# Will this change to a Trainium2 kernel pass its check?

The kernel runs 3 model parts in a row (eva02, sana, gemma270) on the 8 cores of one Trainium2 chip. It is written with Tile and Bass and kept as a source tree under src/, which a build step joins into one file. The check builds it, runs it in the instruction-level simulator with the race detector on, and compares the outputs with a reference. The source before the change passes.

## The change

~~~diff
--- a/src/common/arena.py
+++ b/src/common/arena.py
@@ -1,7 +1,7 @@
 from concourse import mybir
 F32, BF16 = mybir.dt.float32, mybir.dt.bfloat16
 SLOT, SLOTS = 7168, 14
-SIZES = {"consts": 6656, "rows": 5120, "cache": 34816, "land": 19520, "work": 46272, "ring": SLOTS * SLOT}
+SIZES = {"consts": 6656, "rows": 4480, "cache": 34816, "land": 19744, "work": 46272, "ring": SLOTS * SLOT}
 REGIONS, TOTAL = {}, 0
 for _name, _size in SIZES.items():
     REGIONS[_name] = (TOTAL, _size)
--- a/src/common/env.py
+++ b/src/common/env.py
@@ -14,10 +14,10 @@
         self.vec_a = Vectors(tc, arena, "vec_a", 1856, [("e_" + n, e(n)) for n in ("g_m", "b_m", "g_hid", "b_hid")]
                              + [("g_" + n, g(n)) for n in ("g_a", "g_a2", "g_m", "g_m2", "g_qn", "g_kn")] + [("g_" + n, g(n)[0, :]) for n in ("cos", "sin")])
         self.vec_b = Vectors(tc, arena, "vec_b", 2624, [("s_" + n, s(n)) for n in ("g_a", "b_a", "g_m", "b_m", "b_q", "b_mup")], overlap=True)
-        self.rows = RowBias(tc, arena, "rows", "rows", 0, 2496, [
-            ("e_b_down", 0, 0, e("b_down")), ("s_b_k", 0, 1344, s("b_k")), ("e_b_up", 32, 0, e("b_up")), ("s_b_v", 32, 1344, s("b_v")),
-            ("e_b_o", 64, 0, e("b_o")), ("s_b_o", 64, 1344, s("b_o")), ("e_b_gate", 96, 0, e("b_gate")), ("s_b_mdown", 96, 1344, s("b_mdown"))])
-        self.normed = None
+        self.rows = RowBias(tc, arena, "rows", "rows", 0, 2176, [
+            ("e_b_gate", 0, 0, e("b_gate")), ("s_b_k", 0, 1344, s("b_k")), ("e_b_up", 32, 0, e("b_up")), ("s_b_v", 32, 1344, s("b_v")),
+            ("e_b_o", 64, 0, e("b_o")), ("s_b_o", 64, 1024, s("b_o")), ("e_b_down", 96, 0, e("b_down")), ("s_b_mdown", 96, 1024, s("b_mdown"))])
+        self.normed = self.kv = None
         self.sems, self.norms = {}, {n: scratch(arena, n, 4160 + 256 * i) for i, n in enumerate(NORMS)}
     def sem(self, name):
         if name not in self.sems:
--- a/src/common/exchange.py
+++ b/src/common/exchange.py
@@ -1,7 +1,7 @@
 from concourse import mybir
 from concourse.replica_groups import get_cc_xor_peer_info
 from src.common.ops import GROUPS
-NAMES = ("h0", "h1", "h2", "h3", "mix", "h_mlp", "stats", "part", "states", "h2_s", "part_s", "tokens", "x2", "parts", "y0", "y1", "sent")
+NAMES = ("h0", "h1", "h2", "h3", "mix", "h_mlp", "stats", "part", "h_s", "states", "h2_s", "part_s", "tokens", "x2", "parts", "y0", "y1", "sent")
 PAIR_INC = 16
 class Exchange:
     def __init__(self, tc, cc):
@@ -42,7 +42,7 @@
                     self.cc.wait_inc(self.sem[name], total, acquire=[out])
                 yield core
 def buffers(t):
-    return [t[n][:] for n in ("b0", "b1", "b2", "b3", "own", "h2T_par", "stat_par", "part_in", "every", "h2T_s_par", "part_s_in", "x_in", "x2_all", "parts")]
+    return [t[n][:] for n in ("b0", "b1", "b2", "b3", "own", "h2T_par", "stat_par", "part_in", "hT_s_par", "every", "h2T_s_par", "part_s_in", "x_in", "x2_all", "parts")]
 def opened(tc, t, rows):
     return tc.collective(replica_groups=GROUPS, shared_outs=buffers(t) + [r[:, :] for r in rows], sems=len(NAMES))
 
--- a/src/eva02/plan.py
+++ b/src/eva02/plan.py
@@ -15,7 +15,7 @@
     "bias": ([128, 3], F32, "work", 44032),
     "bias16": ([128, 8], BF16, "work", 44064),
     "x2": ([128, 1024], F32, "work", 0),
-    "h2T": ([128, 8, 128], BF16, "land", 17472),
+    "h2T": ([128, 8, 128], BF16, "land", 17664),
     "silu": ([128, 3, 448], BF16, "work", 6144),
     "hid": ([128, 2, 1344], BF16, "work", 8832),
     "hidT": ([128, 2, 11, 128], BF16, "work", 14208),
--- a/src/gemma270/plan.py
+++ b/src/gemma270/plan.py
@@ -13,7 +13,7 @@
 ]
 def plan():
     out = {"KT": ([128, 2, 2, 2176], BF16, "cache", 17408), "V": ([128, 2, 17, 256], BF16, "cache", 0),
-           "x_in": ([128, 8, 10], BF16, "land", 15712), "x2_all": ([128, 8, 10], F32, "land", 15872), "parts": ([128, 8, 80], BF16, "land", 16192)}
+           "x_in": ([128, 8, 10], BF16, "land", 15904), "x2_all": ([128, 8, 10], F32, "land", 16064), "parts": ([128, 8, 80], BF16, "land", 16384)}
     at = 40192
     for name, shape, dt in SMALL:
         size = 4 if dt == F32 else 2
--- a/src/main.py
+++ b/src/main.py
@@ -6,9 +6,9 @@
 def input_shard_spec():
     spec = {"eva02_x": (PAIR, None), "gemma270_w_down": (ALL, None)}
     spec |= {f"eva02_w_{n}": (None, ALL) for n in "qkv"} | {f"eva02_b_{n}": (ALL,) for n in "qkv"}
-    spec |= {n: (None, PAIR) for n in ("eva02_w_gate", "eva02_w_up", "sana_w_mup")}
+    spec |= {n: (None, PAIR) for n in ("eva02_w_gate", "eva02_w_up", "sana_w_k", "sana_w_v", "sana_w_mup")}
     spec |= {n: (PAIR, None) for n in ("eva02_w_down", "sana_w_mdown")}
-    spec |= {n: (PAIR,) for n in ("eva02_b_gate", "eva02_b_up", "eva02_g_hid", "eva02_b_hid", "sana_b_mup")}
+    spec |= {n: (PAIR,) for n in ("eva02_b_gate", "eva02_b_up", "eva02_g_hid", "eva02_b_hid", "sana_b_k", "sana_b_v", "sana_b_mup")}
     spec |= {f"gemma270_w_{n}": (None, ALL) for n in ("gate", "up")}
     spec |= {f"gemma270_{n}_past": (ALL, None, None, None) for n in "kv"}
     return spec
--- a/src/sana/attend.py
+++ b/src/sana/attend.py
@@ -38,7 +38,11 @@
 def gather_states(env, s, t):
     nc, ar, bd = env.nc, env.arena, t["bd"]
     ps = ar.bank(3)[:, 0:297].rearrange("p (j f) -> p j f", f=33)
-    p = s.pe.sig(accumulate(nc, s, ar.bank(3)[:, 0:297], [(env.consts.ident, t["every"][:, r, :]) for r in range(8)]))
+    for r in (0, 2, 4, 6, 1, 3, 5, 7):
+        for a, b, n in ((0, 0, 165), (64, 64, 132)) if r % 2 == 0 else ((0, 64, 165), (64, 0, 132)):
+            at = (132 if b else 165) if r % 2 else 0
+            v = nc.tensor.matmul(ar.bank(3)[b:b + 64, at:at + n], env.consts.ident[:, a:a + 64], t["every"][:, r, 0:n], start=r == 0, stop=r == 7)
+    p = s.pe.sig(v)
     got = []
     for q in range(4):
         lane = (s.dve, s.act)[q // 2]
--- a/src/sana/config.py
+++ b/src/sana/config.py
@@ -1,6 +1,8 @@
 EPS = 1e-5
 DEN_EPS = 1e-6
 CHUNK = 384
+HEADS = 18
+HALF = 288
 TILES = 9
 HIDDEN = 1440
 HIDDEN_TILES = 12
--- a/src/sana/enter.py
+++ b/src/sana/enter.py
@@ -4,7 +4,7 @@
 from src.common.warm import spin
 from src.eva02.hidden import add_partner, down_own, residual
 from src.gemma270 import cache, hand
-from src.sana.config import CHUNK, EPS, cols
+from src.sana.config import EPS, HALF, HEADS
 def first_norm(env, s, t, last, x2):
     nc, ar, x, xh, v = env.nc, env.arena, t["y"], t["xh_s"], env.vec_b
     norm = RowNorm(env, s, "s_a", EPS)
@@ -15,9 +15,8 @@
     s.hold(s.dve, b, x)
     norm.chunk(x[:, 512:1024], (s.dve, b))
     norm.finish()
-    s.pe.wait(s.dve, a)
-    for n in range(3):
-        env.rows.open(env.consts.ones, ar.bank(n)[:, 0:CHUNK], "s_b_k", cols(n))
+    for n in range(2):
+        env.rows.open(env.consts.ones, ar.bank(n)[:, 0:HALF], "s_b_k", slice(n * HALF, n * HALF + HALF))
     spin(nc, s, ar, 7, env.consts.ident, t["hidT"][:, 0, 0:4, :].rearrange("p a b -> p (a b)"), 6, [])
     s.act.wait(s.dve, a)
     c = s.act.sig(nc.scalar.copy(x[:, 1024:1152], x[:, 0:128]))
@@ -25,64 +24,87 @@
     before = [(s.act, s.act.n), (s.dve, s.dve.n)]
     q = [norm.apply(xh[:, i * 256:i * 256 + 256], x[:, i * 256:i * 256 + 256]) for i in range(4)]
     tiles = [(xh[:, k % 8 * 128:k % 8 * 128 + 128], q[k % 8 // 2], v("s_g_a", k), v("s_b_a", k), t["hT_s"][:, k, :]) for k in range(9)]
-    return Turner(nc, s, ar, env.consts.ident, tiles, [6, 7, 3], before, lanes=(s.act, s.dve))
-def keys_values(env, s, t, turner):
-    nc, ar, c = env.nc, env.arena, env.consts
-    done, banks, h = [], {0: (0, 1, 2), 1: (3, 4, 5)}, turner.got
-    turner.pair(0)
-    turner.pair(1)
+    return Turner(nc, s, ar, env.consts.ident, tiles, [6, 7], before, lanes=(s.act, s.dve))
+def key_value(env, s, t, tile, h, banks, before=()):
+    nc, ar = env.nc, env.arena
+    if env.kv is None:
+        env.kv = [env.stream.take(s) for _ in range(3)]
+    first, rest, last = (w for _, w in env.kv)
     for i, key in enumerate(("s_b_k", "s_b_v")):
-        if i:
-            s.pe.wait(*h[8])
-            for n in range(3):
-                env.rows.open(c.ones, ar.bank(banks[i][n])[:, 0:CHUNK], key, cols(n))
-        for u in range(3):
-            load, w = env.stream.take(s)
-            for k in range(3):
-                if not i and u * 3 + k in (1, 2, 4):
-                    turner.pair({1: 2, 2: 3, 4: 4}[u * 3 + k])
-                s.pe.wait(*h[u * 3 + k])
-                for n in range(3):
-                    v = nc.tensor.matmul(ar.bank(banks[i][n])[:, 0:CHUNK], t["hT_s"][:, u * 3 + k, :], w[:, k, cols(n)], start=False, stop=u * 3 + k == 8)
-                    if u * 3 + k == 8:
-                        done.append(s.pe.sig(v))
-            env.stream.give(s, load, done[-1] if u == 2 else s.pe.sig(v))
-    got = []
-    for n in range(3):
-        s.act.wait(s.pe, done[n])
-        k_read = s.act.sig(nc.scalar.activation(out=t["kk"][:, cols(n)], in_=ar.bank(banks[0][n])[:, 0:CHUNK], func=FN.Relu))
-    for n in range(3):
-        s.dve.wait(s.pe, done[3 + n])
-        out = t["vv"][:, n * 12:n * 12 + 12, 0:32]
-        got.append(s.dve.sig(nc.vector.tensor_copy(out, ar.bank(banks[1][n])[:, 0:CHUNK].rearrange("p (a b) -> p a b", b=32))))
-    s.hold(s.act, k_read - 1, ar.pairs[0])
-    s.hold(s.act, k_read, ar.pairs[1])
-    s.hold(s.dve, got[0], ar.pairs[1])
-    s.hold(s.dve, got[2], ar.pairs[2])
-    return got
-def state(env, s, t, v_ready):
+        out = [ar.bank(b)[:, 0:HALF] for b in banks[i]]
+        w = lambda k, i=i: rest[:, i, k - 6] if k > 5 else (last if i else first)[:, k]
+        if tile or i:
+            for n in range(2):
+                env.rows.open(env.consts.ones, out[n], key, slice(n * HALF, n * HALF + HALF))
+        if tile and i:
+            for n in range(2):
+                for k in range(9):
+                    v = nc.tensor.matmul(out[n], h(k), w(k)[:, n * HALF:n * HALF + HALF], start=False, stop=k == 8)
+                yield i, n, s.pe.sig(v)
+            continue
+        for k in range(9):
+            if k in before and not i:
+                before[k]()
+            src = h(k)
+            for n in range(2):
+                v = nc.tensor.matmul(out[n], src, w(k)[:, n * HALF:n * HALF + HALF], start=False, stop=k == 8)
+                if k == 8:
+                    yield i, n, s.pe.sig(v)
+def evacuate(env, s, t, tile, banks, i, n, p):
+    nc, src = env.nc, env.arena.bank(banks[i][n])[:, 0:HALF]
+    lane = s.dve if i else s.act
+    lane.wait(s.pe, p)
+    if i:
+        out = t["vv"][:, tile, 9 * n:9 * n + 9, 0:32]
+        return lane, lane.sig(nc.vector.tensor_copy(out, src.rearrange("p (a b) -> p a b", b=32)))
+    return lane, lane.sig(nc.scalar.activation(out=t["kk"][:, tile, n * HALF:n * HALF + HALF], in_=src, func=FN.Relu))
+def state(env, s, t, got):
     nc, ar = env.nc, env.arena
-    s.pe.wait(s.act, s.act.n)
-    s.pe.wait(s.pool, s.pool.n)
-    ps = ar.bank(6)[:, 0:297].rearrange("p (j f) -> p j f", f=33)
-    for j in range(9):
-        s.pe.wait(s.dve, v_ready[j // 3])
-        for q in range(4):
-            v = nc.tensor.matmul(ps[q * 32:q * 32 + 32, j], t["kk"][:, j * 128 + q * 32:j * 128 + q * 32 + 32], t["vv"][:, 4 * j + q, :], start=True, stop=True)
-    p = s.pe.sig(v)
-    s.dve.wait(s.pe, p)
-    s.hold(s.dve, s.dve.sig(nc.vector.tensor_copy(t["state"][:], ar.bank(6)[:, 0:297])), t["state"], ar.pairs[3])
+    ps = ar.bank(6)[:, 0:165].rearrange("p (j f) -> p j f", f=33)
+    for h in range(HEADS):
+        for w in got[h // 9]:
+            s.pe.wait(*w)
+        j, r = h // 4, slice(h % 4 * 32, h % 4 * 32 + 32)
+        for tile in range(2):
+            v = nc.tensor.matmul(ps[r, j], t["kk"][:, tile, h * 32:h * 32 + 32], t["vv"][:, tile, h, :], start=tile == 0, stop=tile == 1)
+    s.dve.wait(s.pe, s.pe.sig(v))
+    s.dve.sig(nc.vector.tensor_copy(t["state"][64:128, 0:132], ar.bank(6)[64:128, 0:132]))
+    s.hold(s.dve, s.dve.sig(nc.vector.tensor_copy(t["state"][0:64, :], ar.bank(6)[0:64, 0:165])), t["state"], ar.pairs[3])
+OWN, PAR = ((0, 1), (2, 3)), ((4, 5), (0, 1))
 def run(env, s, t, loads):
     nc = env.nc
     x2 = add_partner(env, s, t)
     last = down_own(env, s, t, loads, cache.Keys(env, s, t, 1, [4, 5], lanes=(s.act,)))
     s.pool.wait(s.pe, last[1])
-    s.pool.sig(nc.gpsimd.memset(t["vv"][:, :, 32:33], 1.0))
+    s.pool.sig(nc.gpsimd.memset(t["vv"][:, :, :, 32:33], 1.0))
     s.pool.sig(nc.gpsimd.memset(t["bd"][:], 0.0))
     hand.prepare(env, s, t)
     turner = first_norm(env, s, t, last, x2)
-    state(env, s, t, keys_values(env, s, t, turner))
+    turner.pair(0)
+    turner.pair(1)
+    def h(k):
+        s.pe.wait(*turner.got[k])
+        return t["hT_s"][:, k, :]
+    pairs, got = env.arena.pairs, {}
+    for i, n, p in key_value(env, s, t, 0, h, OWN, {1: lambda: turner.pair(2), 2: lambda: turner.pair(3), 4: lambda: turner.pair(4)}):
+        got[i, n] = evacuate(env, s, t, 0, OWN, i, n, p)
+    s.hold(*got[0, 1], pairs[0])
+    s.hold(*got[1, 1], pairs[1])
     s.hold_all(turner.got[-3:], t["hT_s"])
+    s.hold(s.pe, s.pe.n, pairs[2], pairs[3])
     s.uses(*(t[n] for n in ("xh_s", "kk", "vv", "bd", "part_in", "x2", "hidT")))
     s.reads(env.vec_b.cols, env.consts.half, env.rows.tile)
+def partner(env, s, t):
+    got = [[], []]
+    s.hold(s.pool, s.pool.sig(env.nc.gpsimd.memset(t["state"][64:128, 132:165], 0.0)), t["state"])
+    for i, n, p in key_value(env, s, t, 1, lambda k: t["hT_s_par"][:, k, :], PAR):
+        got[n].append(evacuate(env, s, t, 1, PAR, i, n, p))
+    for load, _ in env.kv:
+        env.stream.give(s, load, s.pe.n)
+    state(env, s, t, got)
+    pairs = env.arena.pairs
+    s.hold(*got[1][0], pairs[2])
+    s.hold(*got[1][1], pairs[0])
+    s.uses(t["kk"], t["vv"], t["hT_s_par"])
+    s.reads(env.consts.half, env.rows.tile)
 
--- a/src/sana/layer.py
+++ b/src/sana/layer.py
@@ -23,6 +23,10 @@
 def enter_section(env, t, ex, loads):
     with env.lanes.section("s_enter") as s:
         enter.run(env, s, t, loads)
+    ex.to_partner(("h_s", t["hT_s_par"][:], t["hT_s"][:]))
+    env.stream.settle()
+    with env.lanes.section("s_keys") as s:
+        enter.partner(env, s, t)
     ex.gather("states", t["every"][:], t["state"][:])
     env.stream.settle()
 def attention_section(env, t, ex):
--- a/src/sana/loads.py
+++ b/src/sana/loads.py
@@ -2,7 +2,10 @@
 def three(w, u):
     return Load((3, 1152), by_rows(w, 3 * u, 3 * u + 3))
 def loads(g):
-    out = [three(g(n), u) for n in ("w_k", "w_v", "w_q", "w_o") for u in range(3)]
+    kv = [(lambda v, i=i: v[:, i], by_rows(g(n), 6, 9)) for i, n in enumerate(("w_k", "w_v"))]
+    rest = [(lambda v, f=f, pick=pick: f(pick(v)), src) for pick, parts in kv for f, src in parts]
+    out = [Load((6, 576), by_rows(g("w_k"), 0, 6)), Load((2, 3, 576), rest), Load((6, 576), by_rows(g("w_v"), 0, 6))]
+    out += [three(g(n), u) for n in ("w_q", "w_o") for u in range(3)]
     for k in range(0, 9, 2):
         n = min(2, 9 - k)
         out.append(Load((n, 1440), by_rows(g("w_mup"), k, k + n)))
--- a/src/sana/plan.py
+++ b/src/sana/plan.py
@@ -1,11 +1,11 @@
 from src.common.ops import BF16, F32
 PLAN = {
     "xh_s": ([128, 1152], BF16, "work", 0),
-    "state": ([128, 297], BF16, "work", 2304),
+    "state": ([128, 165], BF16, "work", 2304),
     "rden": ([128, 3, 12], F32, "work", 2912),
     "hT_s": ([128, 9, 128], BF16, "work", 4096),
-    "kk": ([128, 1152], BF16, "work", 6400),
-    "vv": ([128, 36, 33], BF16, "work", 8704),
+    "kk": ([128, 2, 576], BF16, "work", 6400),
+    "vv": ([128, 2, 18, 33], BF16, "work", 8704),
     "mix_s": ([128, 1152], BF16, "work", 11104),
     "mixT": ([128, 9, 128], BF16, "work", 13408),
     "bd": ([128, 9, 132], BF16, "work", 15712),
@@ -15,8 +15,9 @@
     "h2T_s": ([128, 9, 128], BF16, "work", 37888),
     "part_s": ([128, 1152], BF16, "work", 11104),
     "y1": ([128, 1152], BF16, "work", 22144),
-    "every": ([128, 8, 297], BF16, "land", 6336),
-    "h2T_s_par": ([128, 9, 128], BF16, "land", 11104),
-    "part_s_in": ([128, 1152], BF16, "land", 13408),
+    "every": ([128, 8, 165], BF16, "land", 6336),
+    "hT_s_par": ([128, 9, 128], BF16, "land", 8992),
+    "h2T_s_par": ([128, 9, 128], BF16, "land", 11296),
+    "part_s_in": ([128, 1152], BF16, "land", 13600),
 }
 
--- a/src/schedule.py
+++ b/src/schedule.py
@@ -21,19 +21,19 @@
     st.fence("h_mlp")
     st.add(eva[12:])
     st.add(gemma_loads.keys(g, 1))
-    st.add(sana[:5])
+    st.add(sana[:3])
     st.fence("stats")
-    st.add(sana[5:7])
+    st.add(sana[3:4])
     st.fence("part")
-    st.add(sana[7:13])
+    st.add(sana[4:10])
     st.fence("states")
-    st.add(sana[13:14])
+    st.add(sana[10:11])
     st.add(gemma_loads.keys(g, 2))
-    st.add(sana[14:17])
+    st.add(sana[11:14])
     st.add(gemma_loads.keys(g, 3))
-    st.add(sana[17:19])
+    st.add(sana[14:16])
     st.fence("h2_s")
-    st.add(sana[19:])
+    st.add(sana[16:])
     st.add(gemma_loads.weights(g))
 def run(env, outs):
     add_loads(env)
~~~

## Review

The change splits the sana keys and values between partners and adds an "h_s" exchange. How does src/sana/enter.py order key, value and state work, and which banks, waits and holds does it carry before the change?

~~~text
$ cat -n src/sana/enter.py | sed -n '1,80p'
1	from src.common.norm import RowNorm
2	from src.common.ops import FN
3	from src.common.turn import Turner
4	from src.common.warm import spin
5	from src.eva02.hidden import add_partner, down_own, residual
6	from src.gemma270 import cache, hand
7	from src.sana.config import CHUNK, EPS, cols
8	def first_norm(env, s, t, last, x2):
9	    nc, ar, x, xh, v = env.nc, env.arena, t["y"], t["xh_s"], env.vec_b
10	    norm = RowNorm(env, s, "s_a", EPS)
11	    a = residual(env, s, t, last, 0, x2)
12	    norm.chunk(x[:, 0:512], (s.dve, a))
13	    norm.chunk(x[:, 0:128])
14	    b = residual(env, s, t, last, 1, x2)
15	    s.hold(s.dve, b, x)
16	    norm.chunk(x[:, 512:1024], (s.dve, b))
17	    norm.finish()
18	    s.pe.wait(s.dve, a)
19	    for n in range(3):
20	        env.rows.open(env.consts.ones, ar.bank(n)[:, 0:CHUNK], "s_b_k", cols(n))
21	    spin(nc, s, ar, 7, env.consts.ident, t["hidT"][:, 0, 0:4, :].rearrange("p a b -> p (a b)"), 6, [])
22	    s.act.wait(s.dve, a)
23	    c = s.act.sig(nc.scalar.copy(x[:, 1024:1152], x[:, 0:128]))
24	    s.hold(s.act, c, x)
25	    before = [(s.act, s.act.n), (s.dve, s.dve.n)]
26	    q = [norm.apply(xh[:, i * 256:i * 256 + 256], x[:, i * 256:i * 256 + 256]) for i in range(4)]
27	    tiles = [(xh[:, k % 8 * 128:k % 8 * 128 + 128], q[k % 8 // 2], v("s_g_a", k), v("s_b_a", k), t["hT_s"][:, k, :]) for k in range(9)]
28	    return Turner(nc, s, ar, env.consts.ident, tiles, [6, 7, 3], before, lanes=(s.act, s.dve))
29	def keys_values(env, s, t, turner):
30	    nc, ar, c = env.nc, env.arena, env.consts
31	    done, banks, h = [], {0: (0, 1, 2), 1: (3, 4, 5)}, turner.got
32	    turner.pair(0)
33	    turner.pair(1)
34	    for i, key in enumerate(("s_b_k", "s_b_v")):
35	        if i:
36	            s.pe.wait(*h[8])
37	            for n in range(3):
38	                env.rows.open(c.ones, ar.bank(banks[i][n])[:, 0:CHUNK], key, cols(n))
39	        for u in range(3):
40	            load, w = env.stream.take(s)
41	            for k in range(3):
42	                if not i and u * 3 + k in (1, 2, 4):
43	                    turner.pair({1: 2, 2: 3, 4: 4}[u * 3 + k])
44	                s.pe.wait(*h[u * 3 + k])
45	                for n in range(3):
46	                    v = nc.tensor.matmul(ar.bank(banks[i][n])[:, 0:CHUNK], t["hT_s"][:, u * 3 + k, :], w[:, k, cols(n)], start=False, stop=u * 3 + k == 8)
47	                    if u * 3 + k == 8:
48	                        done.append(s.pe.sig(v))
49	            env.stream.give(s, load, done[-1] if u == 2 else s.pe.sig(v))
50	    got = []
51	    for n in range(3):
52	        s.act.wait(s.pe, done[n])
53	        k_read = s.act.sig(nc.scalar.activation(out=t["kk"][:, cols(n)], in_=ar.bank(banks[0][n])[:, 0:CHUNK], func=FN.Relu))
54	    for n in range(3):
55	        s.dve.wait(s.pe, done[3 + n])
56	        out = t["vv"][:, n * 12:n * 12 + 12, 0:32]
57	        got.append(s.dve.sig(nc.vector.tensor_copy(out, ar.bank(banks[1][n])[:, 0:CHUNK].rearrange("p (a b) -> p a b", b=32))))
58	    s.hold(s.act, k_read - 1, ar.pairs[0])
59	    s.hold(s.act, k_read, ar.pairs[1])
60	    s.hold(s.dve, got[0], ar.pairs[1])
61	    s.hold(s.dve, got[2], ar.pairs[2])
62	    return got
63	def state(env, s, t, v_ready):
64	    nc, ar = env.nc, env.arena
65	    s.pe.wait(s.act, s.act.n)
66	    s.pe.wait(s.pool, s.pool.n)
67	    ps = ar.bank(6)[:, 0:297].rearrange("p (j f) -> p j f", f=33)
68	    for j in range(9):
69	        s.pe.wait(s.dve, v_ready[j // 3])
70	        for q in range(4):
71	            v = nc.tensor.matmul(ps[q * 32:q * 32 + 32, j], t["kk"][:, j * 128 + q * 32:j * 128 + q * 32 + 32], t["vv"][:, 4 * j + q, :], start=True, stop=True)
72	    p = s.pe.sig(v)
73	    s.dve.wait(s.pe, p)
74	    s.hold(s.dve, s.dve.sig(nc.vector.tensor_copy(t["state"][:], ar.bank(6)[:, 0:297])), t["state"], ar.pairs[3])
75	def run(env, s, t, loads):
76	    nc = env.nc
77	    x2 = add_partner(env, s, t)
78	    last = down_own(env, s, t, loads, cache.Keys(env, s, t, 1, [4, 5], lanes=(s.act,)))
79	    s.pool.wait(s.pe, last[1])
80	    s.pool.sig(nc.gpsimd.memset(t["vv"][:, :, 32:33], 1.0))
~~~

Those lines show the wait at line 18 on residual chunk 0 before banks 0 to 2 open, the pool wait at line 66, and bank 3 last in the turner. The change drops all three. Which banks do down_own and residual write and read, and on which engines, before the row biases open banks 0 to 3?

~~~text
$ cat -n src/eva02/hidden.py | sed -n '1,80p'
1	from src.common.ops import ADD, FN, MULT, SUB
2	from src.common.turn import Turner
3	from src.common.warm import spin
4	from src.eva02.config import EPS, HIDDEN_TILES, half, width
5	from src.gemma270 import cache
6	def scalars(env, s, t):
7	    nc, m = env.nc, (env.norms["e_h"], env.norms["e_p"])
8	    s.dve.sig(nc.vector.tensor_copy(t["stat_all"][:, 0], t["stat"][:]))
9	    n = s.dve.sig(nc.vector.tensor_copy(t["stat_all"][:, 1], t["stat_par"][:]))
10	    s.dve.wait(s.dve, n)
11	    flat, ready = t["stat_all"][:].rearrange("p a b c -> p (a b) c"), []
12	    for i in (1, 0):
13	        src = flat[:, 1:3] if i else flat[:, 0:4:3]
14	        n = s.dve.sig(nc.vector.bn_aggr(out=m[i]["mv"][:], in_=src))
15	        s.act.wait(s.dve, n)
16	        ready.append(s.act.sig(nc.scalar.activation(out=m[i]["rs"][:], in_=m[i]["mv"][:, 1:2], func=FN.Abs_reciprocal_sqrt, bias=env.consts.eps[EPS], scale=1.0)))
17	    s.uses(*(x for y in m for x in (y["mv"], y["rs"])), t["stat_all"], t["stat_par"], t["stat"])
18	    s.reads(env.consts.small)
19	    return m, ready[::-1]
20	def turned(env, s, t, tile, m, ready, banks, free, lanes):
21	    nc, v, hid, h = env.nc, env.vec_a, t["hid"][:, tile], []
22	    s.dve.wait(s.act, ready)
23	    for a, b in ((0, 256), (256, 768), (768, 1344)):
24	        n = s.dve.sig(nc.vector.tensor_scalar(out=hid[:, a:b], in0=hid[:, a:b], scalar1=m["mv"][:, 0:1], scalar2=m["rs"][:], op0=SUB, op1=MULT))
25	        h += [(s.dve, n)] * ((b - a + 127) // 128)
26	    tiles = []
27	    for k in range(HIDDEN_TILES):
28	        w = width(k)
29	        tiles.append((hid[:, k * 128:k * 128 + w], h[k], v("e_g_hid", k)[0:w], v("e_b_hid", k)[0:w], t["hidT"][0:w, tile, k, :]))
30	    return Turner(nc, s, env.arena, env.consts.ident, tiles, banks, free, lanes)
31	def product(env, s, t, tile, k, ch, w, bank, first):
32	    p = width(k)
33	    return env.nc.tensor.matmul(env.arena.bank(bank), t["hidT"][0:p, tile, k, :], w[0:p, k % 3, half(ch)], start=first and k == 0, stop=k == 10)
34	def down_partner(env, s, t):
35	    nc, ar = env.nc, env.arena
36	    keys = cache.turn_keys(env, s, t, 0, [4, 5, 6, 7], lanes=(s.act, s.dve))
37	    m, ready = scalars(env, s, t)
38	    for ch in range(2):
39	        v = env.rows.open(env.consts.ones, ar.bank(2 + ch), "e_b_down", half(ch))
40	    s.hold(s.pe, s.pe.sig(v), ar.pairs[1])
41	    s.reads(env.rows.tile)
42	    spin(nc, s, ar, 0, env.consts.ident, t["h2T"][:].rearrange("p a b -> p (a b)")[:, 0:512], 5, [])
43	    par = turned(env, s, t, 1, m[1], ready[1], [4, 5], keys, (s.act, s.dve))
44	    par.pair(0)
45	    par.pair(1)
46	    spin(nc, s, ar, 0, env.consts.ident, t["h2T"][:].rearrange("p a b -> p (a b)")[:, 0:512], 2, [])
47	    own = turned(env, s, t, 0, m[0], ready[0], [6, 7], keys, (s.act, s.dve))
48	    loads, last = [], {}
49	    for k in range(HIDDEN_TILES):
50	        if k % 3 == 0:
51	            loads.append(env.stream.take(s))
52	            if k == 0:
53	                env.stream.lift("stats", s, s.pe, s.pe.n)
54	        s.pe.wait(*par.got[k])
55	        for ch in range(2):
56	            v = product(env, s, t, 1, k, ch, loads[-1][1], ch, True)
57	            if k == 10:
58	                last[ch] = s.pe.sig(v)
59	        if k in (0, 2, 4, 6):
60	            par.pair(k // 2 + 2)
61	        elif k < 10:
62	            own.pair({1: 0, 3: 1, 5: 2, 7: 3, 8: 4, 9: 5}[k])
63	    s.act.wait(s.pe, last[0])
64	    s.hold(s.act, s.act.sig(nc.scalar.copy(t["part_out"][:, 0:512], ar.bank(0))), t["part_out"], ar.pairs[0])
65	    s.dve.wait(s.pe, last[1])
66	    s.hold(s.dve, s.dve.sig(nc.vector.tensor_copy(t["part_out"][:, 512:1024], ar.bank(1))), t["part_out"], ar.pairs[0])
67	    s.hold_all(par.got[-3:], ar.pairs[2])
68	    s.hold_all(own.got[-3:], ar.pairs[3], t["hidT"])
69	    s.hold(s.pe, last[1], t["hid"], t["h2T"])
70	    s.reads(env.consts.half, env.vec_a.cols)
71	    return loads
72	def down_own(env, s, t, loads, keys):
73	    last = {}
74	    for ch in range(2):
75	        for k in range(HIDDEN_TILES):
76	            v = product(env, s, t, 0, k, ch, loads[k // 3][1], 2 + ch, False)
77	            if k == 10:
78	                last[ch] = s.pe.sig(v)
79	            elif k % 4 == 1 and keys.left:
80	                keys.group()
~~~

Those lines show down_own writing banks 2 and 3 and src/sana/enter.py line 78 gives Keys banks 4 and 5; lines 73 to 79 of hidden.py do not reach residual, which stays open. Hazards: lost waits on banks and on the pool memset, section order across the new exchange, exchange counts, land and rows bytes, load order, PSUM start flags. Which files define the lanes, holds, settle, fence, lift, take and give?

~~~text
$ grep -rnE 'def (hold|hold_all|uses|reads|section|settle|fence|lift|take|give|sig|wait|open|residual|to_partner|gather|group|pair|add|deliver)\b|"(h2T_s_par|part_s_in|every|h2T|x_in|x2_all|parts|stat_par|rows|land)"' src
src/sana/layer.py:20:    s.uses(*(t[n] for n in ("xh_s", "hT_s", "every", "qT", "bd", "mix_s", "mixT", "rden", "y")))
src/sana/layer.py:26:    ex.gather("states", t["every"][:], t["state"][:])
src/sana/layer.py:37:    def take(self, i, free):
src/sana/layer.py:52:        par = mlp.gelu(env, s, t, 1, (3, 4, 5), mlp.up(env, s, t["h2T_s_par"], up, (3, 4, 5), range(9), give=True, after=keys))
src/sana/layer.py:64:        s.uses(t["h2T_s"], t["h2T_s_par"])
src/sana/layer.py:71:        x, y = s.dve.sig(nc.vector.tensor_tensor(out=t["x3"][:], in0=t["x3"][:], in1=t["part_s_in"][:], op=ADD)), []
src/sana/layer.py:73:        def residual(n, p):
src/sana/layer.py:87:        s.uses(t["x3"], t["part_s_in"], t["hidT_s"], *env.arena.pairs[1:4])
src/sana/layer.py:89:    ex.swap("tokens", t["x_in"][:], t["hand"][:].rearrange("p s k b -> p s (k b)"), block=True)
src/sana/plan.py:18:    "every": ([128, 8, 297], BF16, "land", 6336),
src/sana/plan.py:19:    "h2T_s_par": ([128, 9, 128], BF16, "land", 11104),
src/sana/plan.py:20:    "part_s_in": ([128, 1152], BF16, "land", 13408),
src/sana/attend.py:41:    p = s.pe.sig(accumulate(nc, s, ar.bank(3)[:, 0:297], [(env.consts.ident, t["every"][:, r, :]) for r in range(8)]))
src/schedule.py:47:        ex.to_partner(("h2_s", t["h2T_s_par"][:], t["h2T_s"][:]))
src/schedule.py:49:        ex.to_partner(("part_s", t["part_s_in"][:], t["part_s"][:]))
src/common/rowbias.py:12:    def wait(self, s):
src/common/rowbias.py:14:    def open(self, ones, out, key, cols, stop=False):
src/common/turn.py:6:    def pair(self, i):
src/common/arena.py:4:SIZES = {"consts": 6656, "rows": 5120, "cache": 34816, "land": 19520, "work": 46272, "ring": SLOTS * SLOT}
src/common/stream.py:13:    def add(self, loads):
src/common/stream.py:15:    def fence(self, name):
src/common/stream.py:17:    def lift(self, name, s, lane, count):
src/common/stream.py:54:    def take(self, s):
src/common/stream.py:60:    def give(self, s, n, count):
src/common/stream.py:64:    def settle(self):
src/common/lanes.py:5:    def sig(self, inst):
src/common/lanes.py:9:    def wait(self, other, n):
src/common/lanes.py:21:    def hold(self, lane, n, *tensors):
src/common/lanes.py:23:    def hold_all(self, waits, *tensors):
src/common/lanes.py:26:    def uses(self, *tensors):
src/common/lanes.py:28:    def reads(self, *tensors):
src/common/lanes.py:46:    def section(self, name):
src/common/env.py:17:        self.rows = RowBias(tc, arena, "rows", "rows", 0, 2496, [
src/common/exchange.py:4:NAMES = ("h0", "h1", "h2", "h3", "mix", "h_mlp", "stats", "part", "states", "h2_s", "part_s", "tokens", "x2", "parts", "y0", "y1", "sent")
src/common/exchange.py:9:    def gather(self, name, out, in_, pattern="R p f -> S p R f", block=False):
src/common/exchange.py:23:    def to_partner(self, *transfers):
src/common/exchange.py:45:    return [t[n][:] for n in ("b0", "b1", "b2", "b3", "own", "h2T_par", "stat_par", "part_in", "every", "h2T_s_par", "part_s_in", "x_in", "x2_all", "parts")]
src/gemma270/layer.py:18:    ex.gather("x2", t["x2_all"][:], t["x2_g"][:].rearrange("p k b -> p (k b)"))
src/gemma270/layer.py:27:    ex.gather("parts", t["parts"][:], t["part"][:])
src/gemma270/mlp.py:7:    nc, v, x = env.nc, env.vec_a, t["x2_all"]
(65 lines in all)
~~~

Settle is at stream.py line 64. How do take, give, fence, lift and settle order the ring loads, and would the sana loads held across the "h_s" exchange ever make settle or a fence block?

~~~text
$ cat -n src/common/stream.py | sed -n '1,80p'
1	from src.common.arena import BF16, SLOTS, SLOT
2	class Load:
3	    def __init__(self, shape, parts):
4	        self.shape, self.parts = shape, parts
5	class Stream:
6	    def __init__(self, tc, arena):
7	        self.nc, self.arena = tc.nc, arena
8	        self.filled = [tc.alloc_semaphore(f"filled{i}") for i in range(SLOTS)]
9	        self.level = [0] * SLOTS
10	        self.slots = [arena.place(f"slot{i}", [128, SLOT // 2], BF16, "ring", i * SLOT) for i in range(SLOTS)]
11	        self.fences = {}
12	        self.loads, self.issued, self.taken, self.credit, self.target = [], 0, 0, {}, {}
13	    def add(self, loads):
14	        self.loads += loads
15	    def fence(self, name):
16	        self.fences[name] = len(self.loads)
17	    def lift(self, name, s, lane, count):
18	        del self.fences[name]
19	        self.pump(s, after=(lane, count))
20	    def slot(self, n):
21	        return self.slots[n % SLOTS]
22	    def view(self, n):
23	        shape = self.loads[n].shape
24	        size = 1
25	        for d in shape:
26	            size *= d
27	        flat = self.slot(n)[:, 0:size]
28	        if len(shape) == 1:
29	            return flat
30	        names = " ".join("abc"[:len(shape)])
31	        return flat.rearrange(f"p ({names}) -> p {names}", **dict(zip("abc", shape)))
32	    def pump(self, s, upto=None, after=None):
33	        if after:
34	            self.nc.sync.wait_ge(after[0].sem, after[1])
35	        while self.issued < min([upto or len(self.loads), len(self.loads), *self.fences.values()]):
36	            n = self.issued
37	            if n >= SLOTS:
38	                if n - SLOTS not in self.credit:
39	                    return
40	                lane, count = self.credit[n - SLOTS]
41	                if lane is not None:
42	                    self.nc.sync.wait_ge(lane.sem, count)
43	            view = self.view(n)
44	            for pick, src in self.loads[n].parts:
45	                self.nc.sync.dma_start(out=pick(view), in_=src).then_inc(self.filled[n % SLOTS], 16)
46	                self.level[n % SLOTS] += 16
47	            self.target[n] = self.level[n % SLOTS]
48	            s.hold(s.pe, max(s.pe.n, 1), self.slot(n))
49	            self.issued += 1
50	    def peek(self, n):
51	        return self.view(n)
52	    def landed(self, n):
53	        return self.filled[n % SLOTS], self.target[n]
54	    def take(self, s):
55	        n = self.taken
56	        self.taken += 1
57	        s.pe.wait_dma(self.filled[n % SLOTS], self.target[n])
58	        s.late.append((self.slot(n), lambda: n in self.credit))
59	        return n, self.view(n)
60	    def give(self, s, n, count):
61	        self.credit[n] = (s.pe, count)
62	        s.hold(s.pe, count, self.slot(n))
63	        self.pump(s)
64	    def settle(self):
65	        self.credit = {n: (None, 0) for n in self.credit}
66	def by_rows(src, k0, k1, pick=lambda v: v, cols=None, step=1):
67	    src = src[:, :] if cols is None else src[:, cols]
68	    out = []
69	    for k in range(k0, k1, step):
70	        n = min(step, k1 - k)
71	        part = src[k * 128:(k + n) * 128, :].rearrange("(k p) c -> p k c", k=n)
72	        out.append((lambda v, a=k - k0, b=k - k0 + n: pick(v)[:, a:b], part))
73	    return out
~~~

The list of definitions names lanes.py lines 5 to 46 as the place of sig, wait, hold, uses and section. What does a section wait for at its start and release at its end, so that lost waits on the pool memset and on banks can be judged?

~~~text
$ cat -n src/common/lanes.py | sed -n '1,75p'
1	from contextlib import contextmanager
2	class Lane:
3	    def __init__(self, eng, sem):
4	        self.eng, self.sem, self.n, self.seen = eng, sem, 0, {}
5	    def sig(self, inst):
6	        inst.then_inc(self.sem, 1)
7	        self.n += 1
8	        return self.n
9	    def wait(self, other, n):
10	        if n > self.seen.get(id(other), 0):
11	            self.seen[id(other)] = n
12	            self.eng.wait_ge(other.sem, n)
13	    def wait_dma(self, sem, n):
14	        self.eng.wait_ge(sem, n)
15	class Section:
16	    def __init__(self, nc, sems):
17	        self.pe, self.act, self.dve, self.pool = (
18	            Lane(e, s) for e, s in zip((nc.tensor, nc.scalar, nc.vector, nc.gpsimd), sems)
19	        )
20	        self.done, self.all, self.read, self.late, self.norm_read = {}, [], [], [], {}
21	    def hold(self, lane, n, *tensors):
22	        self.done.setdefault((lane.sem, n), []).extend(t[:] for t in tensors)
23	    def hold_all(self, waits, *tensors):
24	        for w in waits:
25	            self.hold(*w, *tensors)
26	    def uses(self, *tensors):
27	        self.all.extend(tensors)
28	    def reads(self, *tensors):
29	        self.read.extend(tensors)
30	    def close(self):
31	        first = max(self.pe.n - 1, 1)
32	        for tensor, given in self.late:
33	            if not given():
34	                self.hold(self.pe, first, tensor)
35	        self.hold(self.dve, 1, *self.read)
36	        lanes = [x for x in (self.pe, self.act, self.dve, self.pool) if x.n]
37	        for x in lanes:
38	            self.hold(x, x.n, *self.all)
39	        return self.done
40	class Lanes:
41	    def __init__(self, tc):
42	        self.tc = tc
43	        self.sets = [[tc.alloc_semaphore(f"{e}{i}") for e in ("pe", "act", "dve", "pool")] for i in range(2)]
44	        self.turn = 0
45	    @contextmanager
46	    def section(self, name):
47	        s = Section(self.tc.nc, self.sets[self.turn])
48	        self.turn ^= 1
49	        done = {}
50	        with self.tc.tile_critical(name=name, done=done):
51	            yield s
52	            done.update(s.close())
~~~

Section close releases every tile in uses at the last count of each lane with signals, pool included; take reads a target set at issue, and settle frees given loads only. How entry waits is still open. How does exchange.py count the semaphore of a transfer such as "h_s", and does it guard the receiver's buffer against an early write by the partner?

~~~text
$ cat -n src/common/exchange.py | sed -n '1,60p'
1	from concourse import mybir
2	from concourse.replica_groups import get_cc_xor_peer_info
3	from src.common.ops import GROUPS
4	NAMES = ("h0", "h1", "h2", "h3", "mix", "h_mlp", "stats", "part", "states", "h2_s", "part_s", "tokens", "x2", "parts", "y0", "y1", "sent")
5	PAIR_INC = 16
6	class Exchange:
7	    def __init__(self, tc, cc):
8	        self.tc, self.cc, self.sem = tc, cc, dict(zip(NAMES, cc.sems))
9	    def gather(self, name, out, in_, pattern="R p f -> S p R f", block=False):
10	        self._broadcast(name, out, in_, block, repeat=pattern)
11	    def swap(self, name, out, in_, pattern="R P S F -> S P R F", block=False):
12	        self._broadcast(name, out, in_, block, rearrange=pattern)
13	    def _broadcast(self, name, out, in_, block, **how):
14	        inc = self.cc.remote_dma_broadcast_einops(out, in_, remote_sem=self.sem[name], local_sem=self.sem["sent"], **how)
15	        self.cc.wait_inc(self.sem["sent"], self.tc.nc.gpsimd.remote_dma_broadcast_local_sem_inc, acquire_for_writing=[in_], block_collective=True)
16	        self.cc.wait_inc(self.sem[name], inc, acquire=[out], block_collective=block)
17	    def _arms(self):
18	        for arm in self.tc.SwitchCoreId([mybir.EngineType.Pool]):
19	            core = arm.logical % 128
20	            yield core % 8, lambda x, arm=arm, core=core: get_cc_xor_peer_info(core, x, node_id_4=arm.node_id_4)
21	    def _send(self, name, out, in_, peer, **how):
22	        self.cc.remote_dma(out, in_, remote_sem=self.sem[name], pid=peer.peer_pid, routing_id=peer.peer_routing_id, dma_engine_mask=peer.peer_dma_mask, **how)
23	    def to_partner(self, *transfers):
24	        for _, route in self._arms():
25	            peer = route(1)
26	            for name, out, in_ in transfers:
27	                self._send(name, out, in_, peer, local_sem=self.sem["sent"])
28	            total = len(transfers) * bin(peer.peer_dma_mask).count("1")
29	            self.cc.wait_inc(self.sem["sent"], total, acquire_for_writing=[x[2] for x in transfers], block_collective=True)
30	        for name, out, _ in transfers:
31	            self.cc.wait_inc(self.sem[name], PAIR_INC, acquire=[out])
32	    def to_first(self, name, slot, in_):
33	        for rank, route in self._arms():
34	            if rank:
35	                self._send(name, slot(rank), in_, route(rank))
36	    def on_first(self, name, out, announce=True):
37	        for rank, route in self._arms():
38	            if rank == 0:
39	                core = route.__defaults__[1]
40	                total = sum(bin(get_cc_xor_peer_info(core + r, r).peer_dma_mask).count("1") for r in range(1, 8))
41	                if announce:
42	                    self.cc.wait_inc(self.sem[name], total, acquire=[out])
43	                yield core
44	def buffers(t):
45	    return [t[n][:] for n in ("b0", "b1", "b2", "b3", "own", "h2T_par", "stat_par", "part_in", "every", "h2T_s_par", "part_s_in", "x_in", "x2_all", "parts")]
46	def opened(tc, t, rows):
47	    return tc.collective(replica_groups=GROUPS, shared_outs=buffers(t) + [r[:, :] for r in rows], sems=len(NAMES))
~~~

Which tiles lie in land and work at which offsets, and where does each start flag and fence lift of the sections near s_enter stand?

~~~text
$ grep -rnE '"land", |ar\.place|arena\.place|"work", (0|[0-9]{3,4}|1[0-9]{4})\)|start=|\.lift\(|def scratch|def residual|def add_partner' src
src/sana/layer.py:42:            env.stream.lift("h2_s", s, s.pe, s.pe.n)
src/sana/layer.py:73:        def residual(n, p):
src/sana/mlp.py:18:            nc.tensor.matmul(ar.bank(5 + n)[:, 0:CHUNK], *pair(k, n), start=False, stop=False)
src/sana/mlp.py:51:            x = nc.tensor.matmul(ps, w[:, first(m):first(m) + 128], src[:, k, :], start=k == 0 and m % 4 == 0, stop=k == 8 and m % 4 == 3)
src/sana/mlp.py:82:                x = nc.tensor.matmul(ar.bank(banks[n])[:, 0:CHUNK], t["hidT_s"][r, tile, k, :], loads[k // 3][1][r, k % 3, cols(n)], start=not bias and k == 0, stop=k == 11)
src/sana/plan.py:3:    "xh_s": ([128, 1152], BF16, "work", 0),
src/sana/plan.py:4:    "state": ([128, 297], BF16, "work", 2304),
src/sana/plan.py:5:    "rden": ([128, 3, 12], F32, "work", 2912),
src/sana/plan.py:6:    "hT_s": ([128, 9, 128], BF16, "work", 4096),
src/sana/plan.py:7:    "kk": ([128, 1152], BF16, "work", 6400),
src/sana/plan.py:8:    "vv": ([128, 36, 33], BF16, "work", 8704),
src/sana/plan.py:9:    "mix_s": ([128, 1152], BF16, "work", 11104),
src/sana/plan.py:10:    "mixT": ([128, 9, 128], BF16, "work", 13408),
src/sana/plan.py:11:    "bd": ([128, 9, 132], BF16, "work", 15712),
src/sana/plan.py:16:    "part_s": ([128, 1152], BF16, "work", 11104),
src/sana/plan.py:18:    "every": ([128, 8, 297], BF16, "land", 6336),
src/sana/plan.py:19:    "h2T_s_par": ([128, 9, 128], BF16, "land", 11104),
src/sana/plan.py:20:    "part_s_in": ([128, 1152], BF16, "land", 13408),
src/sana/enter.py:46:                    v = nc.tensor.matmul(ar.bank(banks[i][n])[:, 0:CHUNK], t["hT_s"][:, u * 3 + k, :], w[:, k, cols(n)], start=False, stop=u * 3 + k == 8)
src/sana/enter.py:71:            v = nc.tensor.matmul(ps[q * 32:q * 32 + 32, j], t["kk"][:, j * 128 + q * 32:j * 128 + q * 32 + 32], t["vv"][:, 4 * j + q, :], start=True, stop=True)
src/sana/attend.py:17:            env.stream.lift("states", s, s.pe, p)
src/sana/attend.py:36:        nc.tensor.matmul(ar.bank(5 + n)[:, 0:CHUNK], c.ident, t["y"][:, cols(n)], start=False, stop=False)
src/sana/attend.py:63:            v = nc.tensor.matmul(ps[:, j], t["qT"][:, 3 * b + j, :], t["bd"][:, 3 * b + j, :], start=True, stop=True)
src/schedule.py:40:    t = env.arena.place_all(eva02_plan.PLAN | sana_plan.PLAN | gemma_plan.plan())
src/common/rowbias.py:5:        self.tile = arena.place(name, [128, width], BF16, region, at)
src/common/rowbias.py:16:        return self.nc.tensor.matmul(out, ones[p:p + 1, :], self.tile[p:p + 1, at + cols.start:at + cols.stop], start=True, stop=stop)
src/common/norm.py:2:def scratch(arena, name, at):
src/common/norm.py:3:    p = lambda n, w, o: arena.place(f"{name}_{n}", [128, w], F32, "consts", at + o)
src/common/warm.py:6:        v = nc.tensor.matmul(arena.bank(bank)[:, 0:width], lhsT, rhs, start=True, stop=True)
src/common/stream.py:10:        self.slots = [arena.place(f"slot{i}", [128, SLOT // 2], BF16, "ring", i * SLOT) for i in range(SLOTS)]
src/common/consts.py:13:        self.full = arena.place("tables_f", [128, 2, 128], F32, "consts", 0)
src/common/consts.py:14:        self.half = arena.place("tables_b", [128, 3, 128], BF16, "consts", 1024)
src/common/consts.py:15:        self.small = arena.place("small", [128, 8], F32, "consts", 1792)
src/common/consts.py:17:        self.first = arena.place("first_rows", [128, 128], BF16, "consts", 6400)
src/common/vectors.py:9:        self.rows = arena.place(name + "_rows", [128, 128], BF16, "consts", at + 512)
src/common/vectors.py:10:        self.cols = arena.place(name + "_cols", [128, 128], F32, "consts", at)
src/common/linear.py:8:        v = nc.tensor.matmul(out, lhsT, rhs, start=not opened and k == 0, stop=k == len(pairs) - 1)
src/gemma270/mlp.py:21:    s.pe.sig(nc.tensor.matmul(env.arena.bank(2)[:, 0:16], env.consts.ident, env.consts.half[:, 1, 0:16], start=True, stop=True))
src/gemma270/mlp.py:53:    s.pe.sig(nc.tensor.matmul(ar.bank(6)[:, 0:16], env.consts.ident, env.consts.half[:, 1, 0:16], start=True, stop=True))
src/gemma270/plan.py:16:           "x_in": ([128, 8, 10], BF16, "land", 15712), "x2_all": ([128, 8, 10], F32, "land", 15872), "parts": ([128, 8, 80], BF16, "land", 16192)}
(81 lines in all)
~~~

exchange.py sends straight into the partner's buffer; no line there checks that the receiver is done, so it is worth seeing which tiles share bytes in land. Line 51 of src/sana/mlp.py starts just one group in four of a bank, a hint on PSUM start. Which tiles in src/eva02/plan.py lie at land 8992 to 11296, where hT_s_par now lands?

~~~text
$ grep -rnE '"(land|work)", |"cache", |def residual|def add_partner|part_in|stat_par|h2T_par|"own"|"b[0-3]"|ex\.(to_partner|gather|swap|to_first)|\.lift\(' src/eva02
src/eva02/layer.py:6:    ex.to_partner(*((f"h{i}", t[f"b{i}"][:], t[f"a{i}"][:]) for i in range(4)))
src/eva02/layer.py:9:    ex.swap("mix", t["own"][:], t["mix"][:])
src/eva02/layer.py:13:    ex.to_partner(("h_mlp", t["h2T_par"][:], t["h2T"][:]))
src/eva02/layer.py:17:    ex.to_partner(("stats", t["stat_par"][:], t["stat"][:]))
src/eva02/layer.py:21:    ex.to_partner(("part", t["part_in"][:], t["part_out"][:]))
src/eva02/gate.py:19:        src, banks, done = t[("h2T", "h2T_par")[tile]], (2 * pair, 2 * pair + 1), []
src/eva02/gate.py:35:            env.stream.lift("h_mlp", s, s.pe, done[1])
src/eva02/gate.py:53:    s.uses(t["h2T"], t["h2T_par"])
src/eva02/plan.py:3:    "trig": ([128, 2, 1024], BF16, "work", 0),
src/eva02/plan.py:4:    "expand": ([128, 2, 8, 64], BF16, "work", 4096),
src/eva02/plan.py:5:    "angles": ([128, 2, 8, 32], BF16, "work", 8192),
src/eva02/plan.py:6:    "raw": ([128, 3, 1024], BF16, "work", 9216),
src/eva02/plan.py:7:    "x4": ([128, 4, 1024], BF16, "work", 15360),
src/eva02/plan.py:8:    "xh": ([128, 2, 1024], BF16, "work", 9216),
src/eva02/plan.py:9:    "w_gain": ([128, 3, 8, 128], BF16, "work", 23552),
src/eva02/plan.py:10:    "turn": ([128, 2, 2, 512], BF16, "work", 15360),
src/eva02/plan.py:11:    "probs": ([128, 6, 2, 512], BF16, "work", 23552),
src/eva02/plan.py:12:    "recip": ([128, 512], F32, "work", 35840),
src/eva02/plan.py:13:    "x_own": ([128, 1024], BF16, "work", 39936),
src/eva02/plan.py:14:    "xh_m": ([128, 1024], BF16, "work", 37888),
src/eva02/plan.py:15:    "bias": ([128, 3], F32, "work", 44032),
src/eva02/plan.py:16:    "bias16": ([128, 8], BF16, "work", 44064),
src/eva02/plan.py:17:    "x2": ([128, 1024], F32, "work", 0),
src/eva02/plan.py:18:    "h2T": ([128, 8, 128], BF16, "land", 17472),
src/eva02/plan.py:19:    "silu": ([128, 3, 448], BF16, "work", 6144),
src/eva02/plan.py:20:    "hid": ([128, 2, 1344], BF16, "work", 8832),
src/eva02/plan.py:21:    "hidT": ([128, 2, 11, 128], BF16, "work", 14208),
src/eva02/plan.py:22:    "y": ([128, 1152], BF16, "work", 19840),
src/eva02/plan.py:23:    "part_out": ([128, 1024], BF16, "work", 37888),
src/eva02/plan.py:26:    "own": ([128, 8, 128], BF16, "land", 0),
src/eva02/plan.py:27:    "h2T_par": ([128, 8, 128], BF16, "land", 2048),
src/eva02/plan.py:28:    "part_in": ([128, 1024], BF16, "land", 4096),
src/eva02/plan.py:29:    "stat_par": ([128, 2, 18], F32, "land", 6144),
src/eva02/plan.py:30:    "val": ([128, 8, 128], BF16, "cache", 18432),
src/eva02/plan.py:31:    "qk": ([128, 2, 1024], BF16, "cache", 20480),
src/eva02/plan.py:32:    "m_row": ([128, 1024], BF16, "cache", 24576),
src/eva02/plan.py:33:    "mix": ([128, 8, 128], BF16, "cache", 26624),
src/eva02/plan.py:34:    "max_part": ([128, 8, 2, 2], F32, "cache", 28672),
src/eva02/plan.py:35:    "max_neg": ([128, 2, 8], BF16, "cache", 28800),
src/eva02/plan.py:37:PLAN |= {f"{h}{i}": ([128, 8, 128], BF16, "cache", 8192 * n + 2048 * i) for n, h in enumerate("ab") for i in range(4)}
(53 lines in all)
~~~

src/schedule.py adds the loads with fences and makes exchanges at lines 47 and 49. In what order do the sections and the exchanges before and after enter_section run, and which fences then hold back the shifted sana loads?

~~~text
$ cat -n src/schedule.py | sed -n '1,65p'
1	from src.common import exchange
2	from src.common.outputs import Gathered
3	from src.eva02 import layer as eva02_layer
4	from src.eva02 import loads as eva02_loads
5	from src.eva02 import plan as eva02_plan
6	from src.gemma270 import layer as gemma_layer
7	from src.gemma270 import loads as gemma_loads
8	from src.gemma270 import plan as gemma_plan
9	from src.sana import layer as sana_layer
10	from src.sana import loads as sana_loads
11	from src.sana import plan as sana_plan
12	def add_loads(env):
13	    e, s, g = (lambda n: env.ins["eva02_" + n]), (lambda n: env.ins["sana_" + n]), (lambda n: env.ins["gemma270_" + n])
14	    eva, sana, st = eva02_loads.loads(e), sana_loads.loads(s), env.stream
15	    st.add(eva[:1])
16	    st.fence("start")
17	    st.add(eva[1:10])
18	    st.add(gemma_loads.keys(g, 0))
19	    st.fence("mix")
20	    st.add(eva[10:12])
21	    st.fence("h_mlp")
22	    st.add(eva[12:])
23	    st.add(gemma_loads.keys(g, 1))
24	    st.add(sana[:5])
25	    st.fence("stats")
26	    st.add(sana[5:7])
27	    st.fence("part")
28	    st.add(sana[7:13])
29	    st.fence("states")
30	    st.add(sana[13:14])
31	    st.add(gemma_loads.keys(g, 2))
32	    st.add(sana[14:17])
33	    st.add(gemma_loads.keys(g, 3))
34	    st.add(sana[17:19])
35	    st.fence("h2_s")
36	    st.add(sana[19:])
37	    st.add(gemma_loads.weights(g))
38	def run(env, outs):
39	    add_loads(env)
40	    t = env.arena.place_all(eva02_plan.PLAN | sana_plan.PLAN | gemma_plan.plan())
41	    y0, y1 = (Gathered(env, f"y{i}", t[n], w, outs[i]) for i, (n, w) in enumerate((("y", 1024), ("y1", 1152))))
42	    with exchange.opened(env.tc, t, [y0.rows, y1.rows]) as cc:
43	        ex = exchange.Exchange(env.tc, cc)
44	        sana_layer.enter_section(env, t, ex, eva02_layer.run(env, t, ex))
45	        up = sana_layer.attention_section(env, t, ex)
46	        y0.send(ex)
47	        ex.to_partner(("h2_s", t["h2T_s_par"][:], t["h2T_s"][:]))
48	        down = sana_layer.up_section(env, t, ex, up)
49	        ex.to_partner(("part_s", t["part_s_in"][:], t["part_s"][:]))
50	        sana_layer.down_section(env, t, ex, down)
51	        y1.send(ex)
52	        y1.store(ex, 0, 128)
53	        y0.store(ex, 0, 1024)
54	        gemma_layer.attention_section(env, t, ex)
55	        y1.store(ex, 128, 384)
56	        gemma_layer.mlp_section(env, t, ex)
57	        y1.store(ex, 384, 1024)
58	        gemma_layer.final_section(env, t, outs[2])
~~~

src/eva02/plan.py puts stat_par last of its land inputs, ending at 6144 + 2*18*4 = 6288, so hT_s_par at 8992 meets no earlier eva02 landing; schedule.py moves the stats fence by two sana loads and the part, states and h2_s fences by three. Open: gather_states starts r 0 alone, once per partition half. What do docs say of start and stop on part of a PSUM bank?

~~~text
$ grep -rnE '[Zz]ero.?region|pending.?zero|start ?= ?(True|False)|start flag|`start`|accumulation group|tile_critical.*(entry|enter|wait)|on entry' docs
(library or docs, not printed)
~~~

docs/trainium-docs/memories/02-psum.md lines 13 to 14 and 166 to 169 showed that start clears the has_written bits, not the data, of one bank on the quadrants written, and that, for matmuls without skip_group_check=True, the simulator allows one open group per bank and quadrant until a stop, so r 0 opens all four and r 7 closes them. Open: is the PAIR index the rank's parity, how does Turner wait on two banks, and what does residual read?

~~~text
$ grep -rnE 'PAIR\b.*=|ALL\b.*= |GROUPS =|part_in"|lift\("part"|def residual|bank\(2 \+ ch\)|bank\(2 \+ c|self\.banks|self\.free|banks\[|turner?\.got\[|self\.got|ar\.bank\(self|self\.before|ones =|rows\.wait|pump\(' src
src/main.py:5:ALL, PAIR = ("core_a", "core_b", "hbm"), "hbm"
src/sana/layer.py:15:        return [turner.got[k]]
src/sana/layer.py:17:    s.hold_all(turner.got[-3:], t["h2T_s"])
src/sana/layer.py:73:        def residual(n, p):
src/sana/mlp.py:16:        s.pe.wait(*turner.got[k])
src/sana/mlp.py:20:        p = s.pe.sig(accumulate(nc, s, ar.bank(5 + n)[:, 0:CHUNK], [pair(k, n) for k in (6, 7, 8)], True, turner.got[6:9]))
src/sana/mlp.py:50:            ps = ar.bank(banks[m // 4])[:, m % 4 * 128:m % 4 * 128 + 128]
src/sana/mlp.py:63:        ps = ar.bank(banks[m // 4])[r, m % 4 * 128:m % 4 * 128 + 128]
src/sana/mlp.py:73:            env.rows.open(env.consts.ones, ar.bank(banks[n])[:, 0:CHUNK], "s_b_mdown", cols(n))
src/sana/mlp.py:82:                x = nc.tensor.matmul(ar.bank(banks[n])[:, 0:CHUNK], t["hidT_s"][r, tile, k, :], loads[k // 3][1][r, k % 3, cols(n)], start=not bias and k == 0, stop=k == 11)
src/sana/enter.py:38:                env.rows.open(c.ones, ar.bank(banks[i][n])[:, 0:CHUNK], key, cols(n))
src/sana/enter.py:46:                    v = nc.tensor.matmul(ar.bank(banks[i][n])[:, 0:CHUNK], t["hT_s"][:, u * 3 + k, :], w[:, k, cols(n)], start=False, stop=u * 3 + k == 8)
src/sana/enter.py:53:        k_read = s.act.sig(nc.scalar.activation(out=t["kk"][:, cols(n)], in_=ar.bank(banks[0][n])[:, 0:CHUNK], func=FN.Relu))
src/sana/enter.py:57:        got.append(s.dve.sig(nc.vector.tensor_copy(out, ar.bank(banks[1][n])[:, 0:CHUNK].rearrange("p (a b) -> p a b", b=32))))
src/sana/enter.py:85:    s.hold_all(turner.got[-3:], t["hT_s"])
src/sana/enter.py:86:    s.uses(*(t[n] for n in ("xh_s", "kk", "vv", "bd", "part_in", "x2", "hidT")))
src/sana/attend.py:33:    env.rows.wait(s)
src/common/turn.py:4:        self.nc, self.s, self.arena, self.ident, self.tiles, self.banks = nc, s, arena, ident, tiles, banks
src/common/turn.py:5:        self.got, self.readers, self.free, self.lanes = [], {}, free, lanes or (s.dve, s.act)
src/common/turn.py:7:        nc, s, bank = self.nc, self.s, self.banks[i % len(self.banks)]
src/common/turn.py:8:        for w in self.readers.get(bank, self.free):
src/common/turn.py:26:            self.got.append((lane, lane.sig(v)))
src/common/turn.py:27:        self.readers[bank] = [self.got[-1]]
src/common/turn.py:31:        return self.got
src/common/stream.py:19:        self.pump(s, after=(lane, count))
src/common/stream.py:32:    def pump(self, s, upto=None, after=None):
src/common/stream.py:63:        self.pump(s)
src/common/consts.py:16:        self.ident, self.rot, self.ones = (self.half[:, i, :] for i in range(3))
src/common/ops.py:6:GROUPS = [list(range(8))]
src/common/exchange.py:45:    return [t[n][:] for n in ("b0", "b1", "b2", "b3", "own", "h2T_par", "stat_par", "part_in", "every", "h2T_s_par", "part_s_in", "x_in", "x2_all", "parts")]
src/gemma270/plan.py:2:SMALL = [
src/gemma270/leave.py:17:def residual(env, s, t, p):
src/gemma270/cache.py:13:        self.env, self.s, self.t, self.banks, self.free, self.lanes = env, s, t, banks, free, lanes or (s.act,)
src/gemma270/cache.py:21:        (j, a, z), bank, lane = self.left.pop(0), self.banks[self.n % len(self.banks)], self.lanes[self.n % len(self.lanes)]
src/gemma270/cache.py:22:        for x in self.read.get(bank, self.free):
src/eva02/layer.py:21:    ex.to_partner(("part", t["part_in"][:], t["part_out"][:]))
src/eva02/gate.py:7:    for i, x in enumerate(turner.got[1::2]):
src/eva02/gate.py:25:            env.rows.open(c.ones, ar.bank(banks[i])[:, 0:CHUNK], ("e_b_gate", "e_b_up")[i], chunk(j))
src/eva02/gate.py:29:            done.append(s.pe.sig(accumulate(nc, s, ar.bank(banks[i])[:, 0:CHUNK], pairs, True, ready, before)))
src/eva02/gate.py:40:        silu[n] = s.act.sig(nc.scalar.activation(out=t["silu"][:, n % 3], in_=ar.bank(banks[0])[:, 0:CHUNK], func=FN.Silu))
(51 lines in all)
~~~

The documentation listing pointed to docs/trainium-docs/programming-models/02-tile.md line 118 for tile_critical. Which accesses does such a section wait for at its entry, and may a hold at an early count on one lane release a tile another lane still uses?

~~~text
$ cat -n docs/trainium-docs/programming-models/02-tile.md | sed -n '116,175p'
(library or docs, not printed)
~~~

main.py line 5 makes PAIR the last of three axes, turn.py line 8 waits for a bank's readers, and 02-tile.md says that in a section with done= (lanes.py line 50) Tile holds a body instruction back for prior work on its tensors, and that a tile under several keys counts as finished once all of them are reached. No printed line gave the body of residual, which stays open. Does the changed kernel pass the check?

## Verdict

1. The change halves the key and value columns per core, sends hT_s to the partner, adds section s_keys and gathers two-tile states.
2. Land: stat_par ends at 6144 + 2*18*4 = 6288; every spans 6336 to 6336 + 8*165*2 = 8976; hT_s_par spans 8992 to 11296, where h2T_s_par starts. parts ends at 17664, where h2T starts; h2T ends at 19712, below 19744. No early landing found there.
3. vv: enter.py line 66 waited for the pool memset. Now uses (lanes.py lines 37 to 38) releases vv at each lane's last count, and Tile makes s_keys wait.
4. Banks: the wait at line 18 guarded bank 2. Banks 2 and 3 now open after key matmuls that wait for turned tiles; the norm behind those tiles likely follows residual, whose body was not read. Turner waits for a bank's readers (turn.py line 8). Banks 4, 0 and 6 reach s_keys through holds.
5. Loads: the three held loads are given in s_keys and the stats fence shifts by two, the part, states and h2_s fences by three; settle follows both sections. No block was found, although not every credit was traced.
6. Weightiest: odd ranks never start a group. Start clears the has_written bits, not the data, of the bank on the quadrants written (02-psum.md lines 13 to 14); r 0 covers four quadrants, odd columns first overwrite, and r 7 closes all. From head 18 on, states go to rows 64 to 127 from column 132 and to rows 0 to 63 from column 165, provided PAIR, the last axis (main.py line 5), is rank parity, which is likely. The memset zeroes unused state columns.

Forecast: passes.

## The check

~~~text
tile_stack_eva02_sana_gemma270.py: 48 modules, 2018 lines
Relative error of output 0 in the simulator: 4.927e-03
Relative error of output 1 in the simulator: 4.373e-03
Relative error of output 2 in the simulator: 5.818e-03
1 passed
~~~

## What the pass rests on

The kernel passed with errors near 5e-03, but the pass did not show why. The likely carrier is the wait on got in state, which stands where state waited on the last act and pool counts and on dve at v_ready. Does the simulator's library say whether RaceCondition comes from missing order itself or from the timing of accesses?

~~~text
$ grep -rnE 'RaceCondition|SemaphoreRace|vector.?clock|happens.?before|potentially conflicting' lib/concourse
(library or docs, not printed)
~~~

Do the two lines that wait on got in state occur once, and does any other line between the tile 1 evacuation and the state matmuls order the tensor engine behind act and dve?

~~~text
$ cat -n src/sana/enter.py | sed -n '28,107p'
28	def key_value(env, s, t, tile, h, banks, before=()):
29	    nc, ar = env.nc, env.arena
30	    if env.kv is None:
31	        env.kv = [env.stream.take(s) for _ in range(3)]
32	    first, rest, last = (w for _, w in env.kv)
33	    for i, key in enumerate(("s_b_k", "s_b_v")):
34	        out = [ar.bank(b)[:, 0:HALF] for b in banks[i]]
35	        w = lambda k, i=i: rest[:, i, k - 6] if k > 5 else (last if i else first)[:, k]
36	        if tile or i:
37	            for n in range(2):
38	                env.rows.open(env.consts.ones, out[n], key, slice(n * HALF, n * HALF + HALF))
39	        if tile and i:
40	            for n in range(2):
41	                for k in range(9):
42	                    v = nc.tensor.matmul(out[n], h(k), w(k)[:, n * HALF:n * HALF + HALF], start=False, stop=k == 8)
43	                yield i, n, s.pe.sig(v)
44	            continue
45	        for k in range(9):
46	            if k in before and not i:
47	                before[k]()
48	            src = h(k)
49	            for n in range(2):
50	                v = nc.tensor.matmul(out[n], src, w(k)[:, n * HALF:n * HALF + HALF], start=False, stop=k == 8)
51	                if k == 8:
52	                    yield i, n, s.pe.sig(v)
53	def evacuate(env, s, t, tile, banks, i, n, p):
54	    nc, src = env.nc, env.arena.bank(banks[i][n])[:, 0:HALF]
55	    lane = s.dve if i else s.act
56	    lane.wait(s.pe, p)
57	    if i:
58	        out = t["vv"][:, tile, 9 * n:9 * n + 9, 0:32]
59	        return lane, lane.sig(nc.vector.tensor_copy(out, src.rearrange("p (a b) -> p a b", b=32)))
60	    return lane, lane.sig(nc.scalar.activation(out=t["kk"][:, tile, n * HALF:n * HALF + HALF], in_=src, func=FN.Relu))
61	def state(env, s, t, got):
62	    nc, ar = env.nc, env.arena
63	    ps = ar.bank(6)[:, 0:165].rearrange("p (j f) -> p j f", f=33)
64	    for h in range(HEADS):
65	        for w in got[h // 9]:
66	            s.pe.wait(*w)
67	        j, r = h // 4, slice(h % 4 * 32, h % 4 * 32 + 32)
68	        for tile in range(2):
69	            v = nc.tensor.matmul(ps[r, j], t["kk"][:, tile, h * 32:h * 32 + 32], t["vv"][:, tile, h, :], start=tile == 0, stop=tile == 1)
70	    s.dve.wait(s.pe, s.pe.sig(v))
71	    s.dve.sig(nc.vector.tensor_copy(t["state"][64:128, 0:132], ar.bank(6)[64:128, 0:132]))
72	    s.hold(s.dve, s.dve.sig(nc.vector.tensor_copy(t["state"][0:64, :], ar.bank(6)[0:64, 0:165])), t["state"], ar.pairs[3])
73	OWN, PAR = ((0, 1), (2, 3)), ((4, 5), (0, 1))
74	def run(env, s, t, loads):
75	    nc = env.nc
76	    x2 = add_partner(env, s, t)
77	    last = down_own(env, s, t, loads, cache.Keys(env, s, t, 1, [4, 5], lanes=(s.act,)))
78	    s.pool.wait(s.pe, last[1])
79	    s.pool.sig(nc.gpsimd.memset(t["vv"][:, :, :, 32:33], 1.0))
80	    s.pool.sig(nc.gpsimd.memset(t["bd"][:], 0.0))
81	    hand.prepare(env, s, t)
82	    turner = first_norm(env, s, t, last, x2)
83	    turner.pair(0)
84	    turner.pair(1)
85	    def h(k):
86	        s.pe.wait(*turner.got[k])
87	        return t["hT_s"][:, k, :]
88	    pairs, got = env.arena.pairs, {}
89	    for i, n, p in key_value(env, s, t, 0, h, OWN, {1: lambda: turner.pair(2), 2: lambda: turner.pair(3), 4: lambda: turner.pair(4)}):
90	        got[i, n] = evacuate(env, s, t, 0, OWN, i, n, p)
91	    s.hold(*got[0, 1], pairs[0])
92	    s.hold(*got[1, 1], pairs[1])
93	    s.hold_all(turner.got[-3:], t["hT_s"])
94	    s.hold(s.pe, s.pe.n, pairs[2], pairs[3])
95	    s.uses(*(t[n] for n in ("xh_s", "kk", "vv", "bd", "part_in", "x2", "hidT")))
96	    s.reads(env.vec_b.cols, env.consts.half, env.rows.tile)
97	def partner(env, s, t):
98	    got = [[], []]
99	    s.hold(s.pool, s.pool.sig(env.nc.gpsimd.memset(t["state"][64:128, 132:165], 0.0)), t["state"])
100	    for i, n, p in key_value(env, s, t, 1, lambda k: t["hT_s_par"][:, k, :], PAR):
101	        got[n].append(evacuate(env, s, t, 1, PAR, i, n, p))
102	    for load, _ in env.kv:
103	        env.stream.give(s, load, s.pe.n)
104	    state(env, s, t, got)
105	    pairs = env.arena.pairs
106	    s.hold(*got[1][0], pairs[2])
107	    s.hold(*got[1][1], pairs[0])
~~~

The listing showed exception names but not how the detector decides, so that stays unanswered. In src/sana/enter.py lines 65 to 66 occur once, and no other wait in partner puts the tensor engine behind act or dve. Does the run fail once those two lines are gone?

In section s_keys, evacuate writes the tile 1 half of kk on act and of vv on dve, and state then reads both halves on the tensor engine. Lines 65 and 66 of src/sana/enter.py are the wait in this section that orders those reads after the writes, since Tile does not order the instructions of one section body against each other. Without them, head 0 reads kk and vv of tile 1 with no order behind act and dve, and the race detector should likely report it.

~~~diff
--- a/src/sana/enter.py
+++ b/src/sana/enter.py
@@ -62,8 +62,6 @@
     nc, ar = env.nc, env.arena
     ps = ar.bank(6)[:, 0:165].rearrange("p (j f) -> p j f", f=33)
     for h in range(HEADS):
-        for w in got[h // 9]:
-            s.pe.wait(*w)
         j, r = h // 4, slice(h % 4 * 32, h % 4 * 32 + 32)
         for tile in range(2):
             v = nc.tensor.matmul(ps[r, j], t["kk"][:, tile, h * 32:h * 32 + 32], t["vv"][:, tile, h, :], start=tile == 0, stop=tile == 1)
~~~

The build likely succeeds, and the run should end with a RaceCondition in section s_keys, naming a tensor engine read of kk or vv against the act or dve write of tile 1.

~~~text
tile_stack_eva02_sana_gemma270.py: 48 modules, 2016 lines
E   concourse.bass_interp.WorkerRaceCondition: Worker process crashed during simulation: 1 (exit code 1), 2 (exit code 1), 3 (exit code 1), 4 (exit code 1)
E   Worker 1 raised bass_rust.RaceCondition: Single-core race (core 0)
E   READ(timed_kernel/vv_186) without proper synchronization with prior op WRITE(timed_kernel/vv_186) which is DVE instruction #129, but this READ is only synchronized with DVE instructions through #128.
E   Prior Instruction I-8547 : DVE TensorCopy wait:S[dve0]>=61 out=[dt.bfloat16@timed_kernel/vv_186_set+594:[[1188, 128], [33, 9], [1, 32]]] in=[dt.float32@pair0_set:[[1024, 128], [1, 288]]]  update:S[dve0]++1 layer=timed_kernel
E   Current Instruction I-8560 :  PE Matmult out=[dt.float32@pair3_set:[[1024, 32], [1, 33]]] in=[dt.bfloat16@timed_kernel/vv_186_set+594:[[1188, 128], [1, 33]], dt.bfloat16@timed_kernel/kk_185_set+576:[[1152, 128], [1, 32]]] start_tensor_calc=False stop_tensor_calc=True tile_size=(128, 32) tile_position=(0, 0)  layer=timed_kernel
E   Prior WRITE AP: PhysicalAccessPattern(ap=[[1188, 128], [33, 9], [1, 32]], offset=594, dtype=dt.bfloat16, dynamic_ap_info=None, memref='timed_kernel/vv_186', memsetref='timed_kernel/vv_186_set', shape_register=None, bass_ap=None)
E   Current READ AP: PhysicalAccessPattern(ap=[[1188, 128], [1, 33]], offset=594, dtype=dt.bfloat16, dynamic_ap_info=None, memref='timed_kernel/vv_186', memsetref='timed_kernel/vv_186_set', shape_register=None, bass_ap=None)
E   Shadow view of prior WRITE:1165
E   Shadow view of current READ:1169
E   Prior Instruction Traceback:
E     File "test_sim_stack_eva02_sana_gemma270.py", line 1161, in test_tile_stack_eva02_sana_gemma270
E       _rtest()
E     File "test_sim_stack_eva02_sana_gemma270.py", line 867, in test_tile_stack_eva02_sana_gemma270
E       _ret = tile_stack_eva02_sana_gemma270_kernel(tc, ins, outs)
E     File "src/main.py:17, in tile_stack_eva02_sana_gemma270_kernel
E       schedule__run(common_env__Env(tc, common_arena__Arena(tc.nc, ctx), ins), outs)
E     File "src/schedule.py:44, in schedule__run
E       sana_layer__enter_section(env, t, ex, eva02_layer__run(env, t, ex))
E     File "src/sana/layer.py:29, in sana_layer__enter_section
E       sana_enter__partner(env, s, t)
E     File "src/sana/enter.py:99, in sana_enter__partner
E       got[n].append(sana_enter__evacuate(env, s, t, 1, sana_enter__PAR, i, n, p))
E     File "src/sana/enter.py:59, in sana_enter__evacuate
E       return lane, lane.sig(nc.vector.tensor_copy(out, src.rearrange("p (a b) -> p a b", b=32)))
E   Current Instruction Traceback:
E     File "test_sim_stack_eva02_sana_gemma270.py", line 1161, in test_tile_stack_eva02_sana_gemma270
E       _rtest()
E     File "test_sim_stack_eva02_sana_gemma270.py", line 867, in test_tile_stack_eva02_sana_gemma270
E       _ret = tile_stack_eva02_sana_gemma270_kernel(tc, ins, outs)
E     File "src/main.py:17, in tile_stack_eva02_sana_gemma270_kernel
E       schedule__run(common_env__Env(tc, common_arena__Arena(tc.nc, ctx), ins), outs)
E     File "src/schedule.py:44, in schedule__run
E       sana_layer__enter_section(env, t, ex, eva02_layer__run(env, t, ex))
E     File "src/sana/layer.py:29, in sana_layer__enter_section
E       sana_enter__partner(env, s, t)
E     File "src/sana/enter.py:102, in sana_enter__partner
E       sana_enter__state(env, s, t, got)
E     File "src/sana/enter.py:67, in sana_enter__state
E       v = nc.tensor.matmul(ps[r, j], t["kk"][:, tile, h * 32:h * 32 + 32], t["vv"][:, tile, h, :], start=tile == 0, stop=tile == 1)
E   caused by RuntimeError: in instruction I-8560: OpDebugInfo(OpDebugInfoData { op_name: None, tensorizer_id: None, filename: Some("tile_stack_eva02_sana_gemma270.py"), lineno: Some(1677), bass_funcname: Some("sana_enter__state"), kernel_name: Some("test_tile_stack_eva02_sana_gemma270:timed_kernel"), 
E   (The other workers' errors are in this exception's `raised`, and on stderr.)
1 failed
~~~

## Why

In section s_keys of src/sana/enter.py, evacuate fills the tile 1 halves of kk on act and of vv on dve, and state makes the tensor engine wait on the counts in got before its matmuls read them. The changed kernel passed with those waits. With them removed, the run ended in a RaceCondition on core 0: a PE matmul read vv at offset 594 while synchronized with DVE instructions through #128, and the write was #129. The reported race is on vv; the run does not show whether the kk wait alone matters. The runs do not isolate the land offsets, the start flags in gather_states, the bank holds or the vv memset. Before the change and in the version that passed, state waited for its own section's dve copies into vv before reading them; without the got waits, the run raced.

Read before the verdict: src/sana/enter.py:1-80, src/eva02/hidden.py:1-80, src/common/stream.py:1-80, src/common/lanes.py:1-75, src/common/exchange.py:1-60, src/schedule.py:1-65, docs/trainium-docs/programming-models/02-tile.md:116-175.
